# Will this change to a Trainium2 kernel pass its check?

The kernel runs 3 model parts in a row (gpt2xl, stablelm, starcoder3) on the 8 cores of one Trainium2 chip. It is written with Tile and Bass and kept as a source tree under src/, which a build step joins into one file. The check builds it, runs it in the instruction-level simulator with the race detector on, and compares the outputs with a reference. The source before the change passes.

## The change

~~~diff
--- a/src/schedule.py
+++ b/src/schedule.py
@@ -76,80 +76,88 @@
         up.run(m, s, 0, high, [(f,) for f in range(4)])
         mark = finish.run(m, s, (0, 1), low, c2.STATS, enter2.statistics(m, s))
         centred = enter2.centre(m, s, mark)
+        down2.residual(m, s, centred[0])
         up.run(m, s, 0, high, [(f,) for f in range(4, 7)])
         enter2.turn(m, s, centred, low[0])
     enter2.gather(m, x)
     exchanges.send_y0(m, x)
 def ahead(m, x):
     low, high = m.bank[0:4], m.bank[4:8]
-    block(m, x, 5, high)
-    block(m, x, 2, low, lambda s: project3.load(m, s))
+    block(m, x, 5, high, lambda s: project3.load(m, s))
     with section(m, "ahead") as s:
-        ready = ahead2.hidden(m, s, m.bank[4:7])
-        first = ahead2.down(m, s, 0, (m.bank[7], m.bank[0]), ready)
-        second = ahead2.down(m, s, 1, m.bank[1:3], ready)
+        zeros = down2.select(m, s, m.hidA, slice(0, 64))
+        ready = (*ahead2.hidden(m, s, m.bank[0:3]), zeros)
+        first = ahead2.down(m, s, 0, (m.bank[3], m.bank[4]), ready)
+        second = ahead2.down(m, s, 1, (m.bank[5], m.bank[6]), ready)
         first(s)
     enter3.gather_parts(m, x, 0)
     with section(m, "ahead_b") as s:
         second(s)
     enter3.gather_parts(m, x, 1)
-    block(m, x, 3, high, lambda s: enter3.selectors(m, s))
-    block(m, x, 4, low)
-    m.todo.add(hidden2.units(m, m.bank[5:8]) + down2.units(m, (m.bank[7], m.bank[5], m.bank[6])))
+    block(m, x, 2, low, lambda s: enter3.selectors(m, s))
+    m.todo.add(hidden2.units(m, m.bank[5:8]))
 def starcoder3_enter(m, x):
+    low, high = m.bank[0:4], m.bank[4:8]
     with section(m, "rows3") as s:
         mark = enter3.sums(m, s, m.bank[4])
-        weights(m, s, [(m.wo3, "starcoder3_w_o")])
         m.todo.fill(s)
         mark = enter3.spread(m, s, mark, m.bank[0])
         m.todo.fill(s)
         mark = enter3.centre(m, s, mark, m.bank[0])
         h3 = enter3.turn(m, s, mark, m.bank[1])
+        m.todo.fill(s)
         project3.run(m, s, h3, m.bank[2])
-def starcoder3_wait(m, x):
+        m.todo.flush(s)
     project3.scatter(m, x)
     down2.scatter_a(m, x)
+    block(m, x, 3, high)
+    block(m, x, 4, low)
+def starcoder3_attend(m, x):
+    past, new = m.bank[1:3], m.bank[3]
+    with section(m, "scores3") as s:
+        turned = rotary3.key(m, s)
+        q = rotary3.query(m, s, m.bank[0])
+        keys3.load(m, s, m.V3, "v_past", q)
+        weights(m, s, [(m.wo3, "starcoder3_w_o")])
+        m.todo.fill(s)
+        views, marks = scores3.past_scores(m, s, q, past)
+        m.todo.fill(s)
+        new_mark = scores3.new_scores(m, s, rotary3.key_columns(m, s, m.bank[4], turned), new)
+        m.todo.fill(s)
+        m.todo.flush(s)
+        m.act.tick(m.nc.scalar.activation(m.warm, m.minus_half, mybir.ActivationFunctionType.Exp))
+        s.last(m.act, m.warm, m.minus_half)
+    with section(m, "values3") as s:
+        mark = scores3.minus_max(m, s, views, marks, new_mark, new, past, m.bank[0])
+        warm.keep(m, s, m.bank[5], 3)
+        marks = scores3.exponentials(m, s, views, mark, new, past)
+        warm.keep(m, s, m.bank[5], 2)
+        values3.run(m, s, marks, m.bank[4], m.bank[0])
+    values3.gather(m, x)
     with section(m, "finish_b") as s:
         m.todo.fill(s, 2)
         finish.run(m, s, (2, 3, 4, 5), m.bank[0:4], c1.CHUNKS)
         m.todo.fill(s, 3)
     exchanges.gather_rest(m, x)
     exchanges.store_y0(m)
-    with section(m, "own3") as s:
-        enter3.own_columns(m, s)
-        m.stream.load(s, m.bo3w, [(m.bo3w, m.ins["starcoder3_b_o"][None, :].partition_broadcast(24))])
-        m.todo.fill(s, 3)
-def starcoder3_attend(m, x):
-    past, new = m.bank[1:3], m.bank[3]
-    with section(m, "scores3") as s:
-        turned = rotary3.key(m, s)
-        views, marks = scores3.past_scores(m, s, rotary3.query(m, s, m.bank[0]), past)
-        m.todo.fill(s)
-        new_mark = scores3.new_scores(m, s, rotary3.key_columns(m, s, m.bank[4], turned), new)
-        m.todo.flush(s)
-        m.act.tick(m.nc.scalar.activation(m.warm, m.minus_half, mybir.ActivationFunctionType.Exp))
-        s.last(m.act, m.warm, m.minus_half)
-        keys3.load(m, s, m.V3, "v_past", new_mark)
-    exchanges.store_rest(m)
-    with section(m, "values3") as s:
-        mark = scores3.minus_max(m, s, views, marks, new_mark, new, past, m.bank[0])
-        m.todo.fill(s)
-        marks = scores3.exponentials(m, s, views, mark, new, past)
-        m.todo.fill(s, 3)
-        values3.run(m, s, marks, m.bank[4], m.bank[0])
-        m.todo.flush(s)
-    values3.gather(m, x)
+def starcoder3_leave(m, x):
+    m.todo.add(down2.units(m, (m.bank[5], m.bank[6], m.bank[7])))
     for n in range(2):
+        with section(m, f"down2_{n}") as s:
+            if not n:
+                down2.select(m, s, m.hid2, slice(64, 192))
+                enter3.own_columns(m, s)
+                m.stream.load(s, m.bo3w, [(m.bo3w, m.ins["starcoder3_b_o"][None, :].partition_broadcast(24))])
+            m.todo.fill(s, 2)
+            m.todo.flush(s)
         down2.scatter_b(m, x, n)
-    with section(m, "warm3") as s:
-        warm.keep(m, s, m.bank[7], 8)
-def starcoder3_leave(m, x):
     with section(m, "output3") as s:
-        output3.run(m, s, m.bank[6])
+        output3.run(m, s, m.bank[4])
     output3.gather(m, x)
     with section(m, "finish2") as s:
         down2.finish(m, s, m.bank[0])
     down2.send(m, x)
+    exchanges.store_rest(m)
     output3.store(m)
     down2.store(m)
 def phase(m, sems, outs, *stages):
@@ -169,6 +177,6 @@
     phase(m, 3, m.h2T, gpt2xl_middle)
     gpt2xl_up(m)
     phase(m, 5, [*m.recv[0:2], m.h1T, m.y0all], gpt2xl_down)
-    phase(m, 8, [*m.recv[2:6], m.p16, m.p8], ahead, starcoder3_enter)
-    phase(m, 12, [m.recvA, m.recvB, m.q72, m.kn, m.vn, m.mixall, m.y0rest, m.y1a, m.y1b, m.y2], starcoder3_wait, starcoder3_attend, starcoder3_leave)
+    phase(m, 15, [*m.recv[2:6], m.p16, m.p8, m.q72, m.kn, m.vn, m.mixall, m.recvA, m.y0rest], ahead, starcoder3_enter, starcoder3_attend)
+    phase(m, 5, [m.recvB, m.y1a, m.y1b, m.y2], starcoder3_leave)
 
--- a/src/stablelm/ahead.py
+++ b/src/stablelm/ahead.py
@@ -1,7 +1,6 @@
 from concourse import mybir
 from src.common import flip, gemm
 from src.stablelm import config as c
-from src.stablelm.down import residual
 ACT = mybir.ActivationFunctionType
 ALU = mybir.AluOpType
 def tiles(m, s, weights, bank, first=0):
@@ -31,9 +30,8 @@
     s.last(m.dve, m.siluA, m.hidA, *(b.f32 for b in banks))
     return marks
 def down(m, s, n, banks, ready):
-    chains = [[(m.hidA[0:c.frows(f), f, :], m.wd2[0:c.frows(f), f, a:a + 512], 0) for f in range(c.FT)] + residual(m, slice(0, 64), a)
-              for a in (1024 * n, 1024 * n + 512)]
-    outs, mark = gemm.beside(m, s, c.NA, 512, banks, chains, ready[0], later={3: ready[1]})
+    chains = [[(m.hidA[0:c.drows(f), f, :], m.wd2[0:c.drows(f), f, a:a + 512]) for f in range(c.FT)] for a in (1024 * n, 1024 * n + 512)]
+    outs, mark = gemm.beside(m, s, c.NA, 512, banks, chains, ready[0], later={3: ready[1], 5: ready[2]})
     def follow(s):
         for g, line in enumerate((m.dve, m.act)):
             flip.copied(m, s, line, m.partA[n][:, 512 * g:512 * g + 512], outs[g], mark, banks[g])
--- a/src/stablelm/config.py
+++ b/src/stablelm/config.py
@@ -8,4 +8,6 @@
 STATS = [(0, 448), (448, 384), (832, 384), (1216, 384)]
 def frows(f):
     return min(128, FF - 128 * f)
+def drows(f):
+    return 128 if f < 5 else 96
 
--- a/src/stablelm/down.py
+++ b/src/stablelm/down.py
@@ -16,14 +16,20 @@
                 table[r, 16 + a, 64 + 16 * r + a] = 1
     t = m.nc.inline_tensor(table.astype(ml_dtypes.bfloat16), "t_selectors")
     m.stream.load(s, m.sel, [(m.sel[OWN, :], t[bass.ds(m.pid, 1)].rearrange("r p n -> (r p) n"))])
-def residual(m, cols, a):
-    sel, y, cut = m.sel[OWN, cols], m.y0[OWN, :], min(512, c.DIN - a)
-    return [(sel, y[:, a:a + cut], 0)] + ([(sel, y[:, 0:512 - cut], cut)] if cut < 512 else [])
+def residual(m, s, ready):
+    m.pool.wait(ready)
+    m.pool.tick(m.nc.gpsimd.tensor_copy(m.wd2[OWN, 5, 0:c.DIN], m.y0[OWN, :]))
+    m.pool.tick(m.nc.gpsimd.tensor_copy(m.wd2[OWN, 5, c.DIN:c.D], m.y0[OWN, 0:c.D - c.DIN]))
+    s.last(m.pool, m.wd2, m.y0)
+def select(m, s, hid, cols):
+    mark = m.pool.tick(m.nc.gpsimd.tensor_copy(hid[OWN, 5, :], m.sel[OWN, cols]))
+    s.last(m.pool, hid, m.sel)
+    return mark
 def chunk(m, n, bank, s):
     m.todo.flush(s)
     a, ps = 512 * n, bank.f32[:, 0:512]
-    pairs = [(m.hid2[0:c.frows(f), f, :], m.wd2[0:c.frows(f), f, a:a + 512], 0) for f in range(c.FT)]
-    mark = gemm.chain(m, s, ps, bank, pairs + residual(m, slice(64, 192), a), later={4: m.silu_free[0], 5: m.silu_free[1]})
+    pairs = [(m.hid2[0:c.drows(f), f, :], m.wd2[0:c.drows(f), f, a:a + 512]) for f in range(c.FT)]
+    mark = gemm.chain(m, s, ps, bank, pairs, later={4: m.silu_free[0], 5: m.silu_free[1]})
     return lambda s: flip.copied(m, s, (m.dve, m.act)[n % 2], m.part2[n // 2][:, a % 1024:a % 1024 + 512], ps, mark, bank)
 def units(m, banks):
     return [partial(chunk, m, n, banks[n % len(banks)]) for n in range(4)]
--- a/src/stablelm/plan.py
+++ b/src/stablelm/plan.py
@@ -11,15 +11,15 @@
     m.gained = p("gained", "E", 12288, [128, 256], F32)
     m.h1own = [p(f"h1own{j}", "G", 13952 + 512 * j, [128, c.KT, 16]) for j in range(2)]
     m.h1T = p("h1T", "E", 0, [128, 16, 256])
-    m.siluA = p("siluA", "F", 11136, [128, c.FT, c.NA], F32)
-    m.hidA = p("hidA", "B", 41504, [128, c.FT, c.NA])
+    m.siluA = p("siluA", "E", 8960, [128, c.FT, c.NA], F32)
+    m.hidA = p("hidA", "E", 8192, [128, c.FT, c.NA])
     m.partA = [p(f"partA{n}", "F", 2048 * n, [64, c.D // 2]) for n in range(2)]
     m.recvA = p("recvA", "F", 12672, [64, c.D])
-    m.hid2 = p("hid2", "G", 0, [128, c.FT, c.NB])
-    m.silu = [p(f"silu{i}", "G", 1536 + 512 * i, [128, c.NB], F32) for i in range(2)]
+    m.hid2 = p("hid2", "G", 5376, [128, c.FT, c.NB])
+    m.silu = [p(f"silu{i}", "G", 6912 + 512 * i, [128, c.NB], F32) for i in range(2)]
     m.part2 = [p(f"part2{n}", "B", 2048 * n, [128, 1024]) for n in range(2)]
-    m.recvB = p("recvB", "G", 2560, [128, c.D])
-    m.y1 = p("y1own", "G", 6656, [24, c.D])
+    m.recvB = p("recvB", "G", 0, [128, c.D])
+    m.y1 = p("y1own", "C", 0, [24, c.D])
     m.st2 = p("st2", "K", 1824, [96, 5, 6], F32)
     m.mv2 = p("mv2", "K", 2272, [96, 4], F32)
 
--- a/src/starcoder3/plan.py
+++ b/src/starcoder3/plan.py
@@ -4,10 +4,10 @@
     p = m.arena.place
     m.KT3 = p("KT3", "A", 24576, [128, c.PAIRS, c.NJ, 128])
     m.Kn = p("Kn", "E", 0, [128, c.PAIRS, c.NJ, 128])
-    m.V3 = p("V3", "E", 0, [128, c.PAIRS, c.NJ, 128])
+    m.V3 = p("V3", "B", 3584, [128, c.PAIRS, c.NJ, 128])
     m.w3 = p("w3", "B", 0, [128, c.KT, 448])
     m.w3s = p("w3s", "E", 13312, [128, 2, c.KT, 32])
-    m.b3w = p("b3w", "B", 42272, [24, 448])
+    m.b3w = p("b3w", "E", 10496, [24, 448])
     m.p16 = p("p16", "D", 12800, [128, c.DIN])
     m.p8 = p("p8", "D", 16896, [128, c.DIN // 2])
     m.wo3 = p("wo3", "B", 21504, [128, c.KT, 384])
@@ -32,8 +32,8 @@
     m.q72 = p("q72", "F", 16768, [72, 128], F32)
     m.kn = p("kn", "F", 17280, [3, 256], F32)
     m.vn = p("vn", "F", 18304, [3, 256], F32)
-    m.mixall = p("mixall", "B", 39936, [128, 8, 72])
-    m.y2 = p("y2", "E", 0, [24, 8, 384])
+    m.mixall = p("mixall", "B", 41504, [128, 8, 72])
+    m.y2 = p("y2", "E", 8192, [24, 8, 384])
     m.y3low = p("y3low", "H", 3712, [24, 384], F32)
     m.y3 = p("y3", "D", 0, [24, 384])
     m.x3own = p("x3own", "D", 1024, [24, 384])
~~~

## Review

Nothing has been printed beyond the change itself. The change moves tiles such as V3, hidA, hid2, recvB and mixall, and regroups phases. Which tile placements does src/ hold, and at which region offsets?

~~~text
$ grep -rnE 'p\(f?"|place\(' src
src/main.py:23:    tables.place(m)
src/main.py:24:    plan1.place(m)
src/main.py:25:    plan2.place(m)
src/main.py:26:    plan3.place(m)
src/starcoder3/plan.py:3:def place(m):
src/starcoder3/plan.py:5:    m.KT3 = p("KT3", "A", 24576, [128, c.PAIRS, c.NJ, 128])
src/starcoder3/plan.py:6:    m.Kn = p("Kn", "E", 0, [128, c.PAIRS, c.NJ, 128])
src/starcoder3/plan.py:7:    m.V3 = p("V3", "E", 0, [128, c.PAIRS, c.NJ, 128])
src/starcoder3/plan.py:8:    m.w3 = p("w3", "B", 0, [128, c.KT, 448])
src/starcoder3/plan.py:9:    m.w3s = p("w3s", "E", 13312, [128, 2, c.KT, 32])
src/starcoder3/plan.py:10:    m.b3w = p("b3w", "B", 42272, [24, 448])
src/starcoder3/plan.py:11:    m.p16 = p("p16", "D", 12800, [128, c.DIN])
src/starcoder3/plan.py:12:    m.p8 = p("p8", "D", 16896, [128, c.DIN // 2])
src/starcoder3/plan.py:13:    m.wo3 = p("wo3", "B", 21504, [128, c.KT, 384])
src/starcoder3/plan.py:14:    m.gb3 = p("gb3", "K", 1408, [128, 12, 4])
src/starcoder3/plan.py:15:    m.stage3 = p("stage3", "H", 1024, [12, 512])
src/starcoder3/plan.py:16:    m.pick8 = p("pick8", "K", 3808, [128, 48])
src/starcoder3/plan.py:22:    m.x3 = p("x3", "D", 12800, [128, 512])
src/starcoder3/plan.py:23:    m.xhat3 = p("xhat3", "D", 13824, [128, 512])
src/starcoder3/plan.py:24:    m.gained3 = p("gained3", "D", 14848, [128, c.KT, 24], F32)
src/starcoder3/plan.py:25:    m.h3T = p("h3T", "D", 17152, [128, c.KT, 24])
src/starcoder3/plan.py:26:    m.spread = [p("spread0", "G", 13952, [128, 2, 128], F32), p("spread1", "D", 18944, [128, 2, 128], F32)]
src/starcoder3/plan.py:27:    m.st3 = p("st3", "K", 1952, [128, 6], F32)
src/starcoder3/plan.py:28:    m.mv3 = p("mv3", "K", 2272, [128, 4], F32)
src/starcoder3/plan.py:29:    m.q3 = p("q3", "B", 0, [24, 448], F32)
src/starcoder3/plan.py:30:    m.q3low = p("q3low", "B", 1792, [24, 448], F32)
src/starcoder3/plan.py:32:    m.q72 = p("q72", "F", 16768, [72, 128], F32)
src/starcoder3/plan.py:33:    m.kn = p("kn", "F", 17280, [3, 256], F32)
src/starcoder3/plan.py:34:    m.vn = p("vn", "F", 18304, [3, 256], F32)
src/starcoder3/plan.py:35:    m.mixall = p("mixall", "B", 39936, [128, 8, 72])
src/starcoder3/plan.py:36:    m.y2 = p("y2", "E", 0, [24, 8, 384])
src/starcoder3/plan.py:37:    m.y3low = p("y3low", "H", 3712, [24, 384], F32)
src/starcoder3/plan.py:38:    m.y3 = p("y3", "D", 0, [24, 384])
src/starcoder3/plan.py:39:    m.x3own = p("x3own", "D", 1024, [24, 384])
src/starcoder3/plan.py:40:    m.turn = [p(f"turn{i}", "D", 6912 + 512 * i, [72, 128], F32) for i in range(2)]
src/starcoder3/plan.py:41:    m.turn += [p(f"turn{i}", "D", i * 1024, [3, 256], F32) for i in (2, 3)]
src/starcoder3/plan.py:42:    m.P3 = p("P3", "D", 4096, [128, c.NJ, c.NS])
src/starcoder3/plan.py:43:    m.pnew = p("pnew", "D", 5696, [3, 72])
src/starcoder3/plan.py:44:    m.mixT3 = p("mixT3", "D", 5856, [128, 72])
src/starcoder3/plan.py:45:    m.rs = p("rs", "D", 6016, [128, 72], F32)
(156 lines in all)
~~~

That listing stopped at 40 of 156 lines and gave the starcoder3 placements as far as rs. It did not give the other plans. Which placements does the gpt2xl plan make?

~~~text
$ grep -rnE '= \[?p\(f?"' src/gpt2xl
src/gpt2xl/plan.py:5:    m.hT = [p(f"hT{h}", "D", h * 9984, [128, c.KT, c.HALF]) for h in range(2)]
src/gpt2xl/plan.py:7:    m.h2T = [p(f"h2T{i}", "D", at, [128, 8, n, 48]) for i, (at, n) in enumerate(tiles)]
src/gpt2xl/plan.py:8:    m.recv = [p(f"recv{b}", "D", at, [128, c.D]) for b, at in enumerate((9984, 13184, 0, 3200, 6400, 9600))]
src/gpt2xl/plan.py:9:    m.wqk = [p(f"wqk{i}", "E", 3328 * i, [128, c.KT, 128]) for i in range(3)]
src/gpt2xl/plan.py:10:    m.wv = p("wv", "E", 9984, [128, c.KT, 192])
src/gpt2xl/plan.py:11:    m.w24 = p("w24", "E", 14976, [128, c.KT, 192])
src/gpt2xl/plan.py:12:    m.xt = [p(f"xt{b}", "A", 3200 * b, [128, c.D]) for b in range(c.BLOCKS)]
src/gpt2xl/plan.py:13:    m.xhat = [p(f"centred{i}", "F", 3072 + 3200 * i, [128, c.D]) for i in range(3)]
src/gpt2xl/plan.py:14:    m.PT = [p(f"PT{i}", "F", 7680 + 4608 * i, [128, 6, c.HALF]) for i in range(2)]
src/gpt2xl/plan.py:15:    m.mix = [p(f"mix{h}", "F", 16896 + 1536 * h, [128, 3, 192]) for h in range(2)]
src/gpt2xl/plan.py:16:    m.mixown = p("mixown", "F", 0, [96, 8, 192])
src/gpt2xl/plan.py:17:    m.mixT = p("mixT", "F", 4096, [128, c.KT, 96])
src/gpt2xl/plan.py:18:    m.xhat2 = p("xhat2", "F", 7680, [96, c.D])
src/gpt2xl/plan.py:19:    m.h2own = p("h2own", "F", 10880, [128, 2, c.KT, 48])
src/gpt2xl/plan.py:20:    m.part = [p(f"part{i}", "F", 4736 + 3200 * i, [128, c.D]) for i in range(2)]
src/gpt2xl/plan.py:21:    m.QT = [p(f"QT{h}", "G", 2304 * h, [128, c.SLOTS, c.HALF]) for h in range(2)]
src/gpt2xl/plan.py:22:    m.KTr = [p(f"KTr{h}", "G", 4608 + 2304 * h, [128, c.SLOTS, c.HALF]) for h in range(2)]
src/gpt2xl/plan.py:23:    m.V = p("V", "G", 9216, [128, c.BLOCKS, c.SLOTS, 65])
src/gpt2xl/plan.py:24:    m.hid = [p(f"hid{h}", "G", 5376 * h, [128, 6, c.HALF]) for h in range(2)]
src/gpt2xl/plan.py:25:    m.hid6 = [p(f"hid6{h}", "G", 5376 * h + 4608, [128, c.HALF]) for h in range(2)]
src/gpt2xl/plan.py:26:    m.y0 = p("y0own", "G", 10752, [96, c.D])
src/gpt2xl/plan.py:27:    m.xres = p("xres", "H", 0, [96, c.D], F32)
src/gpt2xl/plan.py:28:    m.wo = p("wo", "A", 0, [128, c.KT, c.D])
src/gpt2xl/plan.py:29:    m.wup = p("wup", "B", 0, [128, c.KT, c.FF])
src/gpt2xl/plan.py:30:    m.wdn = p("wdn", "B", 21504, [128, 6, c.D])
src/gpt2xl/plan.py:31:    m.wdn6 = p("wdn6", "B", 40704, [128, 400])
src/gpt2xl/plan.py:32:    m.wup6 = p("wup6", "F", 13408, [128, c.KT, 128])
src/gpt2xl/plan.py:33:    m.rowd = p("rowd", "G", 10752, [96, c.D])
src/gpt2xl/plan.py:34:    m.stage1 = p("stage1", "H", 0, [26, 128])
src/gpt2xl/plan.py:35:    m.stage1b = p("stage1b", "H", 256, [3, 128])
src/gpt2xl/plan.py:36:    m.stage1c = p("stage1c", "H", 512, [33, 128])
src/gpt2xl/plan.py:37:    m.st = [p(f"st{i}", "K", at, [128, 4, 6], F32) for i, at in enumerate((2304, 2112))]
src/gpt2xl/plan.py:38:    m.mv = [p(f"mv{i}", "K", at, [128, 4], F32) for i, at in enumerate((2400, 2208))]
src/gpt2xl/plan.py:39:    m.mx = [p(f"mx{i}", "K", at, [128, 3, 2], F32) for i, at in enumerate((1760, 1824))]
src/gpt2xl/plan.py:40:    m.negm = p("negm", "K", 2432, [128, c.SLOTS, c.BLOCKS])
src/gpt2xl/plan.py:41:    m.rinv = [p(f"rinv{i}", "K", at, [128, 3], F32) for i, at in enumerate((2496, 2240))]
src/gpt2xl/plan.py:42:    m.bv = p("bv", "K", 2528, [128, 192])
src/gpt2xl/plan.py:45:    m.xown = p("xown", "C", 0, [96, c.D])
src/gpt2xl/plan.py:46:    m.rowb = p("rowb", "C", 3200, [96, c.D])
src/gpt2xl/plan.py:47:    m.hTown = p("hTown", "C", 6400, [128, c.KT, 96])
(54 lines in all)
~~~

The listings showed placements only and did not show the stages around them. What does src/schedule.py import, and what is the order of its sections, scatters and gathers before the change, up to enter2.turn?

~~~text
$ cat -n src/schedule.py | sed -n '1,80p'
1	from concourse import mybir
2	from src.common import consts, exchange, warm
3	from src.common.lines import section
4	from src.common.stream import tiled
5	from src.gpt2xl import attention, down, exchanges, finish, front, head24, loads, norm2, pads, project, up, vectors
6	from src.gpt2xl import config as c1
7	from src.stablelm import ahead as ahead2
8	from src.stablelm import config as c2
9	from src.stablelm import down as down2
10	from src.stablelm import enter as enter2
11	from src.stablelm import hidden as hidden2
12	from src.starcoder3 import constants as constants3
13	from src.starcoder3 import enter as enter3
14	from src.starcoder3 import keys as keys3
15	from src.starcoder3 import output as output3
16	from src.starcoder3 import project as project3
17	from src.starcoder3 import rotary as rotary3
18	from src.starcoder3 import scores as scores3
19	from src.starcoder3 import values as values3
20	def weights(m, s, names, *after):
21	    for dst, name in names:
22	        m.stream.load(s, dst, tiled(dst, m.ins[name]), *after)
23	def prologue(m):
24	    front.start(m)
25	    vectors.first(m)
26	    consts.make(m)
27	    scratch = m.mixT.rearrange("p k t -> p (k t)")
28	    consts.pick(m, scratch[:, 0:128].rearrange("p (r a) -> p r a", r=8))
29	    constants3.pick8(m, scratch[:, 128:192].rearrange("p (r a) -> p r a", r=8))
30	    constants3.make(m)
31	    pads.first(m)
32	def gpt2xl_attention(m, x):
33	    head24.gather(m, x)
34	    state = ({}, {}, {})
35	    attention.run_a(m, state)
36	    exchanges.scatter_mix(m, x, 0)
37	    attention.run_b(m, state)
38	    exchanges.scatter_mix(m, x, 1)
39	    with section(m, "own") as s:
40	        project.residual(m, s)
41	        constants3.signed_sine(m, s)
42	    with section(m, "b_down") as s:
43	        loads.bias_down(m, s)
44	    with section(m, "head24") as s:
45	        head24.attend(m, s, m.bank[0:5])
46	def gpt2xl_middle(m, x):
47	    with section(m, "project") as s:
48	        mixT = project.turned(m, s, m.bank[0:2])
49	        keys3.load(m, s, m.Kn, "k_past", m.pe.mark())
50	        hidden2.gate_weights(m, s)
51	        pads.repeated(m, s)
52	        mark = project.multiply(m, s, mixT, m.bank[2:6])
53	        norm2.run(m, s, mark, m.bank[6:8] + m.bank[0:2])
54	    exchanges.gather_h2(m, x)
55	    with section(m, "keys") as s:
56	        norm2.with_bias(m, s)
57	        keys3.turn(m, s, m.bank[2:6])
58	def gpt2xl_up(m):
59	    def loads_of_the_next(mark):
60	        weights(m, s, [(m.wd2, "stablelm_w_down")], mark)
61	        hidden2.up_weights(m, s)
62	        down2.load_selectors(m, s)
63	    with section(m, "up1") as s:
64	        up.run(m, s, 1, m.bank[0:4], ((0, 1, 2, 3), (4, 5, 6)), loads_of_the_next)
65	def block(m, x, b, banks, before=None):
66	    with section(m, f"down{b}") as s:
67	        if before:
68	            before(s)
69	        down.run(m, s, b, banks)
70	    exchanges.scatter_part(m, x, b)
71	def gpt2xl_down(m, x):
72	    low, high = m.bank[0:4], m.bank[4:8]
73	    block(m, x, 0, high)
74	    block(m, x, 1, low)
75	    with section(m, "up0") as s:
76	        up.run(m, s, 0, high, [(f,) for f in range(4)])
77	        mark = finish.run(m, s, (0, 1), low, c2.STATS, enter2.statistics(m, s))
78	        centred = enter2.centre(m, s, mark)
79	        up.run(m, s, 0, high, [(f,) for f in range(4, 7)])
80	        enter2.turn(m, s, centred, low[0])
~~~

The change rewrites residual and adds select in stablelm down. What do the rest of src/stablelm/down.py, its scatters and its finish touch?

~~~text
$ cat -n src/stablelm/down.py | sed -n '1,70p'
1	from functools import partial
2	import ml_dtypes
3	import numpy as np
4	from concourse import bass, mybir
5	from src.common import flip, gemm
6	from src.common.consts import rows_of
7	from src.stablelm import config as c
8	ALU = mybir.AluOpType
9	OWN = slice(64, 96)
10	def load_selectors(m, s):
11	    table = np.zeros((8, 32, c.NA + c.NB), np.float32)
12	    for r in range(8):
13	        for a in range(16):
14	            table[r, a, 16 * r + a if r < 4 else 64 + 16 * r + a] = 1
15	            if r < 4:
16	                table[r, 16 + a, 64 + 16 * r + a] = 1
17	    t = m.nc.inline_tensor(table.astype(ml_dtypes.bfloat16), "t_selectors")
18	    m.stream.load(s, m.sel, [(m.sel[OWN, :], t[bass.ds(m.pid, 1)].rearrange("r p n -> (r p) n"))])
19	def residual(m, cols, a):
20	    sel, y, cut = m.sel[OWN, cols], m.y0[OWN, :], min(512, c.DIN - a)
21	    return [(sel, y[:, a:a + cut], 0)] + ([(sel, y[:, 0:512 - cut], cut)] if cut < 512 else [])
22	def chunk(m, n, bank, s):
23	    m.todo.flush(s)
24	    a, ps = 512 * n, bank.f32[:, 0:512]
25	    pairs = [(m.hid2[0:c.frows(f), f, :], m.wd2[0:c.frows(f), f, a:a + 512], 0) for f in range(c.FT)]
26	    mark = gemm.chain(m, s, ps, bank, pairs + residual(m, slice(64, 192), a), later={4: m.silu_free[0], 5: m.silu_free[1]})
27	    return lambda s: flip.copied(m, s, (m.dve, m.act)[n % 2], m.part2[n // 2][:, a % 1024:a % 1024 + 512], ps, mark, bank)
28	def units(m, banks):
29	    return [partial(chunk, m, n, banks[n % len(banks)]) for n in range(4)]
30	def scatter_a(m, x):
31	    for n in range(2):
32	        x.scatter(m.recvA[:, 1024 * n:1024 * n + 1024], m.partA[n], "R (S a) n -> S (R a) n")
33	def scatter_b(m, x, n):
34	    x.scatter(m.recvB[:, 1024 * n:1024 * n + 1024], m.part2[n], "R (S a) n -> S (R a) n")
35	def finish(m, s, bank):
36	    m.pe.wait(*bank.freed)
37	    for k, (lhsT, src) in enumerate(((m.pick8[0:64, 16:48], m.recvA), (rows_of(m, 8, 32), m.recvB))):
38	        for g in range(4):
39	            inst = m.nc.tensor.matmul(bank.f32[32 * g:32 * g + 32, :], lhsT, src[:, 512 * g:512 * g + 512], start=not k, stop=k == 1,
40	                                      tile_position=(0, 32 * g))
41	    mark = m.pe.tick(inst)
42	    s.last(m.pe, m.pick, m.pick8, m.recvA, m.recvB, bank.f32)
43	    marks = [flip.copied(m, s, (m.dve, m.act)[g % 2], m.y1[:, 512 * g:512 * g + 512], bank.f32[32 * g:32 * g + 24, :], mark, bank)
44	             for g in range(4)]
45	    bank.freed = tuple(marks)
46	def send(m, x):
47	    for dst, rows in ((m.y1a, slice(0, 8)), (m.y1b, slice(8, 24))):
48	        x.gather(dst, m.y1[rows, :], "R a n -> S (R a) n")
49	def store(m):
50	    for to, src in ((0, m.y1a), (64, m.y1b[64:128, :]), (128, m.y1b[0:64, :])):
51	        m.nc.sync.dma_start(m.outs[1][to:to + 64, :], src, cond=m.pid == 0, max_dma_last_dim=2048)
~~~

The change moves hid2 from G 0 and silu from G 1536. Which rows of hid2 does src/stablelm/hidden.py write, on which engines, and how is silu_free made?

~~~text
$ cat -n src/stablelm/hidden.py | sed -n '1,70p'
1	from functools import partial
2	from concourse import mybir
3	from src.common import gemm
4	from src.common.stream import tiled
5	from src.stablelm import config as c
6	ACT = mybir.ActivationFunctionType
7	ALU = mybir.AluOpType
8	def gate_weights(m, s):
9	    m.stream.load(s, m.wg, tiled(m.wg, m.ins["stablelm_w_gate"][:, 0:640]))
10	def up_weights(m, s):
11	    g, u = m.ins["stablelm_w_gate"], m.ins["stablelm_w_up"]
12	    m.stream.load(s, m.wu, tiled(m.wu, u[:, 0:640]))
13	    m.stream.load(s, m.wgu, tiled(m.wgu[:, :, 0:64], g[:, 640:704]) + tiled(m.wgu[:, :, 64:128], u[:, 640:704]))
14	def units(m, banks):
15	    chains = [(f, up) for f in range(c.FT) for up in (False, True)][:2 * c.FT - 1]
16	    return [partial(chain, m, f, up, banks[n % len(banks)]) for n, (f, up) in enumerate(chains)]
17	def chain(m, f, up, bank, s):
18	    w, cols = (m.wgu, slice(0, 128)) if f == 5 else (m.wu if up else m.wg, slice(128 * f, 128 * f + 128))
19	    ps, tmp, r = bank.f32[:, 0:c.NB], m.silu[f % 2], c.frows(f)
20	    mark = gemm.chain(m, s, ps, bank, [(w[:, k, cols], m.h1T[:, 4:12, 16 * k:16 * k + 16]) for k in range(c.KT)])
21	    def follow(s):
22	        if not up:
23	            m.act.wait(mark, *m.silu_free[f % 2])
24	            m.silu_ready[f % 2] = m.act.tick(m.nc.scalar.activation(tmp[0:r, :], ps[0:r, :], ACT.Silu))
25	            bank.freed = (m.silu_ready[f % 2],)
26	            s.last(m.act, bank.f32, tmp)
27	        if up or f == 5:
28	            m.dve.wait(mark, m.silu_ready[f % 2])
29	            for here, there in ((slice(0, 64), slice(64, 128)), (slice(64, 128), slice(0, 64))):
30	                inst = m.nc.vector.tensor_tensor(m.hid2[0:r, f, there], tmp[0:r, here], ps[128 - r:128, here], ALU.mult)
31	            d = m.dve.tick(inst)
32	            bank.freed, m.silu_free[f % 2] = (d,), (d,)
33	            s.last(m.dve, bank.f32, tmp, m.hid2)
34	    return follow
~~~

hidden.py printed DVE writes of hid2 with r rows and set silu_free to the DVE mark, while starcoder3_leave in the change drops the pool mark that select returns for hid2. Hazard: chunk reads hid2 block 5 unordered. The printed hidden.py and down.py did not show how gemm.chain uses later. Which waits does gemm.chain put before the matmul of block 5, and does beside treat later={5: ...} the same way?

~~~text
$ cat -n src/common/gemm.py | sed -n '1,60p'
1	from concourse import mybir
2	def chain(m, s, out, bank, pairs, *ready, later=None):
3	    m.pe.wait(*ready, *bank.freed)
4	    n = len(pairs)
5	    for k, (lhsT, rhs, *at) in enumerate(pairs):
6	        m.pe.wait(*(later or {}).get(k, ()))
7	        to = out[:, at[0]:at[0] + rhs.shape[-1]] if at else out
8	        inst = m.nc.tensor.matmul(to, lhsT, rhs, start=k == 0, stop=k == n - 1)
9	    mark = m.pe.tick(inst)
10	    _listed(m, s, [bank], pairs)
11	    return mark
12	def _listed(m, s, banks, pairs):
13	    seen = set()
14	    for t in (*(bank.f32 for bank in banks), *(t for pair in pairs for t in pair[:2])):
15	        if t.tensor.name not in seen:
16	            seen.add(t.tensor.name)
17	            s.last(m.pe, t)
18	def twins(m, s, rows, cols, bank, pairs, *ready, later=None):
19	    parts = [bank.f32[a:a + rows, 0:cols] for a in (0, 64)]
20	    m.pe.wait(*ready, *bank.freed)
21	    n = len(pairs)
22	    for k, (lhsT, rhs) in enumerate(pairs):
23	        m.pe.wait((later or {}).get(k))
24	        inst = m.nc.tensor.matmul(parts[k % 2], lhsT, rhs, start=k < 2, stop=k >= n - 2, tile_position=(0, 64 * (k % 2)))
25	    mark = m.pe.tick(inst)
26	    _listed(m, s, [bank], pairs)
27	    return parts, mark
28	def beside(m, s, rows, cols, banks, chains, *ready, later=None):
29	    outs = [bank.f32[a:a + rows, 0:cols] for bank, a in zip(banks, (0, 64))]
30	    m.pe.wait(*ready, *banks[0].freed, *banks[1].freed)
31	    for k in range(max(map(len, chains))):
32	        m.pe.wait((later or {}).get(k))
33	        for g in range(2):
34	            for lhsT, rhs, *at in chains[g][k:k + 1]:
35	                a = at[0] if at else 0
36	                inst = m.nc.tensor.matmul(outs[g][:, a:a + rhs.shape[-1]], lhsT, rhs, start=k == 0, stop=k == len(chains[g]) - 1,
37	                                          tile_position=(lhsT.start_partition(), 64 * g))
38	    mark = m.pe.tick(inst)
39	    _listed(m, s, banks, [*chains[0], *chains[1]])
40	    return outs, mark
41	def summed(m, s, out, low, high, tmp, mark, bank):
42	    m.act.wait(mark)
43	    a = m.act.tick(m.nc.scalar.copy(tmp, low))
44	    m.dve.wait(a)
45	    d = m.dve.tick(m.nc.vector.tensor_tensor(out, tmp, high, mybir.AluOpType.add))
46	    bank.freed = (a, d)
47	    s.last(m.act, tmp, bank.f32)
48	    s.last(m.dve, out, tmp, bank.f32)
~~~

gemm.chain waits on later, bank.freed and ready. In section down2_0 chunk's later names no pool mark for hid2 block 5. Does enter3.own_columns in src/starcoder3/enter.py order PE after the pool?

~~~text
$ cat -n src/starcoder3/enter.py | sed -n '1,80p'
1	from concourse import bass, mybir
2	from src.common import norm
3	from src.common.consts import rows_of
4	from src.starcoder3 import config as c
5	ALU = mybir.AluOpType
6	def gather_parts(m, x, n):
7	    x.gather(m.p16[:, 1024 * n:1024 * n + 1024], m.partA[n][1:33:2, :], "R p n -> S (R p) n")
8	    x.gather(m.p8[64 * n:64 * n + 64, :], m.partA[n][33:49:2, :], "R p n -> S (R p) n")
9	def selectors(m, s):
10	    for n, to in enumerate(m.spread):
11	        src = m.ident[:, 64 * n:64 * n + 64].rearrange("p (g t) -> p g t", g=2).unsqueeze(2).to_broadcast([128, 2, 4, 32])
12	        m.dve.tick(m.nc.vector.tensor_copy(to.rearrange("p g (h t) -> p g h t", h=4), src))
13	    s.last(m.dve, *m.spread, m.ident)
14	def sums(m, s, bank):
15	    m.pe.wait(*bank.freed)
16	    for g in range(4):
17	        m.nc.tensor.matmul(bank.f32[c.quadrant(g), :], rows_of(m, 0, 32), m.p16[:, 512 * g:512 * g + 512], start=True, stop=False,
18	                           tile_position=(0, 32 * g))
19	    for g in range(4):
20	        half, a = slice(g // 2 * 64, g // 2 * 64 + 64), g % 2 * 512
21	        inst = m.nc.tensor.matmul(bank.f32[c.quadrant(g), :], m.pick8[half, 0:32], m.p8[half, a:a + 512], start=False, stop=True,
22	                                  tile_position=(g // 2 * 64, 32 * g))
23	    mark = m.pe.tick(inst)
24	    s.last(m.pe, m.p16, m.p8, m.pick, m.pick8, bank.f32)
25	    m.act.wait(mark)
26	    a = m.act.tick(m.nc.scalar.copy(m.x3[64:128, :], bank.f32[64:128, :]))
27	    m.dve.wait(mark)
28	    d = m.dve.tick(m.nc.vector.tensor_copy(m.x3[0:64, :], bank.f32[0:64, :]))
29	    bank.freed = (a, d)
30	    m.dve.wait(a, d)
31	    mark = m.dve.tick(m.nc.vector.bn_stats(m.st3, m.x3))
32	    s.last(m.act, m.x3, bank.f32)
33	    s.last(m.dve, m.x3, m.st3, bank.f32)
34	    return mark
35	def spread(m, s, mark, bank):
36	    m.pe.wait(mark, *bank.freed)
37	    at = 0
38	    for g, n in enumerate((2, 2, 1, 1)):
39	        out, src = bank.f32[:, at:at + 6 * n].rearrange("p (i n) -> p i n", n=6), m.st3.unsqueeze(1).to_broadcast([128, n, 6])
40	        inst, at = m.nc.tensor.matmul(out, m.spread[g // 2][:, g % 2, :], src, start=not g, stop=False, skip_group_check=True), at + 6 * n
41	    mark = m.pe.tick(inst)
42	    s.last(m.pe, *m.spread, m.st3, bank.f32)
43	    return mark
44	def centre(m, s, mark, bank):
45	    m.dve.wait(mark)
46	    mark = m.dve.tick(m.nc.vector.bn_aggr(m.mv3[:, 0:2], bank.f32[:, 0:36].rearrange("p (i n) -> p i n", n=6)))
47	    bank.freed = (mark,)
48	    s.last(m.dve, m.mv3, bank.f32)
49	    root, _ = norm.scales(m, s, m.mv3, c.EPS, mark, bias=False)
50	    return norm.centred(m, s, m.dve, m.xhat3, m.x3, m.mv3, root)
51	def own_columns(m, s):
52	    whole = m.stream.load(s, m.x3w, [(m.x3w[:, 512 * g:512 * g + 512], m.x3[c.tokens(g % 4), :]) for g in range(6)], reads=(m.x3,))
53	    m.stream.load(s, m.x3own, [(m.x3own, m.x3w[:, bass.ds(m.pid * 384, 384)])], whole, reads=(m.x3w,))
54	def turn(m, s, ready, bank):
55	    nc = m.nc
56	    xhat = m.xhat3.rearrange("t (p j) -> t j p", j=4)
57	    m.pe.wait(ready, *bank.freed)
58	    for j in range(4):
59	        inst = nc.tensor.transpose(bank.bf16[:, 128 * j:128 * j + 128], xhat[:, j, :], m.ident)
60	    m.dve.wait(m.pe.tick(inst))
61	    s.last(m.pe, m.xhat3, m.ident, bank.f32)
62	    ps = bank.bf16[:, 0:512].rearrange("p (j g t) -> p g j t", j=4, g=4)
63	    marks = []
64	    for g in (0, 2, 4):
65	        gain, bias = (m.gb3[:, v + g:v + g + 2, :].unsqueeze(3).to_broadcast([128, 2, 4, c.T]) for v in (0, 6))
66	        wide = lambda t: t[:, 4 * g:4 * g + 8, :].rearrange("p (g j) t -> p g j t", j=4)
67	        mark = m.dve.tick(nc.vector.tensor_tensor(wide(m.gained3), ps[:, g % 4:g % 4 + 2, :, 0:c.T], gain, ALU.mult))
68	        m.dve.wait(mark)
69	        marks.append(m.dve.tick(nc.vector.tensor_tensor(wide(m.h3T), wide(m.gained3), bias, ALU.add)))
70	    bank.freed = (mark,)
71	    s.last(m.dve, bank.f32, m.gained3, m.h3T, m.gb3)
72	    return marks
~~~

own_columns makes SP loads only, so it gives PE no pool wait. A second hazard: recv[2] to recv[5] lie at D 0 to 12800, and turn and P3 lie there too. Does src/starcoder3/rotary.py write turn in scores3?

~~~text
$ cat -n src/starcoder3/rotary.py | sed -n '1,60p'
1	from concourse import mybir
2	ALU = mybir.AluOpType
3	def turned(m, s, line, out, src, n, tmps, *ready):
4	    v, h = line.e, src.shape[1]
5	    t1, t2 = (t[0:n, 0:h * 128].rearrange("p (h b e) -> p h b e", h=h, b=2) for t in tmps)
6	    line.wait(*ready)
7	    v.tensor_tensor(t1, src, m.cosb[0:n, :].unsqueeze(1).unsqueeze(2).to_broadcast([n, h, 2, 64]), ALU.mult)
8	    for b in range(2):
9	        mark = line.tick(v.tensor_tensor(t2[:, :, b, :], src[:, :, 1 - b, :], m.ss[0:n, b, :].unsqueeze(1).to_broadcast([n, h, 64]), ALU.mult))
10	    line.wait(mark)
11	    mark = line.tick(v.tensor_tensor(out, t1, t2, ALU.add))
12	    s.last(line, out, src, m.cosb, m.ss, *tmps)
13	    return mark
14	def query(m, s, bank):
15	    halves = lambda t: t.rearrange("p (h b e) -> p h b e", h=1, b=2)
16	    q = turned(m, s, m.dve, halves(m.qr), halves(m.q72), 72, m.turn[0:2])
17	    tp = bank.bf16[:, 0:72]
18	    m.pe.wait(q, *bank.freed)
19	    m.dve.wait(m.pe.tick(m.nc.tensor.transpose(tp, m.qr, m.ident[0:72, 0:72])))
20	    s.last(m.pe, m.qr, m.ident, bank.f32)
21	    for g in range(2):
22	        dst = m.qT3.rearrange("p (g t r h) -> p g t r h", g=2, t=3, r=4)[:, g]
23	        mark = m.dve.tick(m.nc.vector.tensor_copy(dst, tp[:, 36 * g:36 * g + 36].rearrange("p (r t h) -> p t r h", r=4, t=3)))
24	    bank.freed = (mark,)
25	    s.last(m.dve, m.qT3, bank.f32)
26	    return mark
27	def key(m, s):
28	    halves = lambda t: t.rearrange("p (h b e) -> p h b e", h=2, b=2)
29	    m.pool.tick(m.nc.gpsimd.tensor_copy(m.vnb, m.vn))
30	    s.last(m.pool, m.vnb, m.vn)
31	    return turned(m, s, m.pool, halves(m.kr), halves(m.kn), 3, m.turn[2:4])
32	def key_columns(m, s, bank, ready):
33	    tp = bank.bf16
34	    m.pe.wait(ready, *bank.freed)
35	    for g in range(2):
36	        inst = m.nc.tensor.transpose(tp[:, 4 * g:4 * g + 3], m.kr[:, 128 * g:128 * g + 128], m.ident[0:3, 0:3])
37	    m.act.wait(m.pe.tick(inst))
38	    s.last(m.pe, m.kr, m.ident, bank.f32)
39	    mark = m.act.tick(m.nc.scalar.copy(m.kT3, tp[:, 0:8].rearrange("p (g t) -> p g t", g=2)[:, :, 0:3]))
40	    bank.freed = (mark,)
41	    s.last(m.act, m.kT3, bank.f32)
42	    return mark
~~~

The change moves the finish.run of blocks 2 to 5 behind values3. Which tiles does src/gpt2xl/finish.py read in that section, and with which waits?

~~~text
$ cat -n src/gpt2xl/finish.py | sed -n '1,50p'
1	from concourse import mybir
2	from src.common import gemm
3	from src.common.consts import rows_of
4	from src.gpt2xl import config as c
5	ALU = mybir.AluOpType
6	def run(m, s, blocks, banks, chunks, after=None):
7	    lo, n = 16 * c.place(blocks[0]), 16 * len(blocks)
8	    for i in range(0, len(chunks), 2):
9	        pair, use = chunks[i:i + 2], [banks[(i + g) % len(banks)] for g in range(2)]
10	        chains = [[(rows_of(m, 16 * j, n), m.recv[b][:, a:a + size]) for j, b in enumerate(blocks)] for a, size in pair]
11	        outs, read = gemm.beside(m, s, n, 512, use, chains)
12	        for g, (a, size) in enumerate(pair):
13	            m.dve.wait(read)
14	            out, x = m.y0[lo:lo + n, a:a + size], m.xres[lo:lo + n, a:a + size]
15	            mark = m.dve.tick(m.nc.vector.tensor_tensor(out, x, outs[g][:, 0:size], ALU.add))
16	            use[g].freed = (mark,)
17	            s.last(m.dve, use[g].f32, m.xres, m.y0)
18	            if after:
19	                mark = after(i + g, a, size, mark)
20	    return mark
~~~

rotary.py writes turn[2:4] on the pool and finish.run reads recv[2] whole. Which simulator or Tile lines check reads of bytes that another tensor now owns?

~~~text
$ grep -rnE 'another tensor|other tensor'"'"'?s|overwritten by|stale (read|bytes|data)|owner of|clobber' lib/concourse
(library or docs, not printed)
~~~

The search pointed to lib/concourse/bass_interp_rust.pyi line 462, where a read of bytes that belong to another tensor raises by default. What do the lines around it say about ownership?

~~~text
$ cat -n lib/concourse/bass_interp_rust.pyi | sed -n '440,500p'
(library or docs, not printed)
~~~

The comment at bass_interp_rust.pyi lines 461 to 463 describes a check, on by default, under which reading bytes that are unwritten, or that another tensor wrote last, raises. The pool writes of turn are seen in rotary.py; the place of P3 and mixT3 writers and any other readers of recv were not shown. Where in src/ are recv, turn, P3, y0rest and the recv scatter named?

~~~text
$ grep -rnE 'm\.recv\b|m\.recv\[|m\.turn|m\.P3|m\.pnew|m\.mixT3|m\.rs\b|y0rest|m\.collective|DIN =|^NJ|^D =|NS =|NJ =|alloc_sbuf_tensor_at' src
src/starcoder3/config.py:1:T, D, DIN = 24, 3072, 2048
src/starcoder3/config.py:4:PAIRS, NJ = 6, 11
src/starcoder3/config.py:5:NS = 72
src/starcoder3/values.py:9:    pairs = [(m.ones, m.P3[:, j, :]) for j in range(c.NJ)] + [(m.ones[0:3, :], m.pnew)]
src/starcoder3/values.py:11:    rs = m.dve.tick(nc.vector.reciprocal(m.rs, total.f32[:, 0:72]))
src/starcoder3/values.py:17:            nc.tensor.matmul(out[:, cols], m.V3[:, a, j, :], m.P3[:, j, cols], start=j == 0, stop=False)
src/starcoder3/values.py:19:        inst = nc.tensor.matmul(out[:, cols], m.vnb[:, g:g + 128], m.pnew[:, cols], start=False, stop=True)
src/starcoder3/values.py:21:    mark = m.dve.tick(nc.vector.tensor_tensor(m.mixT3, out[:, 0:72], m.rs, ALU.mult))
src/starcoder3/values.py:24:    s.last(m.dve, m.mixT3, m.rs, mix.f32)
src/starcoder3/values.py:26:    x.gather(m.mixall, m.mixT3, "R p n -> S p R n")
src/starcoder3/plan.py:40:    m.turn = [p(f"turn{i}", "D", 6912 + 512 * i, [72, 128], F32) for i in range(2)]
src/starcoder3/plan.py:41:    m.turn += [p(f"turn{i}", "D", i * 1024, [3, 256], F32) for i in (2, 3)]
src/starcoder3/plan.py:42:    m.P3 = p("P3", "D", 4096, [128, c.NJ, c.NS])
src/starcoder3/plan.py:43:    m.pnew = p("pnew", "D", 5696, [3, 72])
src/starcoder3/plan.py:44:    m.mixT3 = p("mixT3", "D", 5856, [128, 72])
src/starcoder3/plan.py:45:    m.rs = p("rs", "D", 6016, [128, 72], F32)
src/starcoder3/scores.py:57:        out.append(m.act.tick(nc.scalar.activation(m.P3[:, 7 * i:7 * i + n, :], views[i], ACT.Exp, scale=c.SCALE)))
src/starcoder3/scores.py:61:    out.append(m.act.tick(nc.scalar.activation(m.pnew, ps, ACT.Exp, scale=c.SCALE)))
src/starcoder3/scores.py:64:    s.last(m.act, m.P3, m.pnew, new.f32, *(b.f32 for b in past))
src/starcoder3/rotary.py:16:    q = turned(m, s, m.dve, halves(m.qr), halves(m.q72), 72, m.turn[0:2])
src/starcoder3/rotary.py:31:    return turned(m, s, m.pool, halves(m.kr), halves(m.kn), 3, m.turn[2:4])
src/schedule.py:171:    phase(m, 5, [*m.recv[0:2], m.h1T, m.y0all], gpt2xl_down)
src/schedule.py:172:    phase(m, 8, [*m.recv[2:6], m.p16, m.p8], ahead, starcoder3_enter)
src/schedule.py:173:    phase(m, 12, [m.recvA, m.recvB, m.q72, m.kn, m.vn, m.mixall, m.y0rest, m.y1a, m.y1b, m.y2], starcoder3_wait, starcoder3_attend, starcoder3_leave)
src/common/arena.py:34:        t = self.nc.alloc_sbuf_tensor_at(name, list(shape), dtype, offset=self.base + start)[:]
src/common/tables.py:18:    m.y0rest = m.nc.dram_tensor("y0rest", [512, 1600], BF16)[:, :]
src/gpt2xl/exchanges.py:11:    x.scatter(m.recv[b], m.part[b % 2], "R (S a) n -> S (R a) n")
src/gpt2xl/exchanges.py:19:    x.gather(m.y0rest, m.y0[0:64, :], "R (i a) n -> S (i R a) n", i=4)
src/gpt2xl/exchanges.py:21:    m.nc.sync.dma_start(m.outs[0][256:768, :], m.y0rest, cond=m.pid == 0, max_dma_last_dim=1600)
src/gpt2xl/plan.py:8:    m.recv = [p(f"recv{b}", "D", at, [128, c.D]) for b, at in enumerate((9984, 13184, 0, 3200, 6400, 9600))]
src/gpt2xl/finish.py:10:        chains = [[(rows_of(m, 16 * j, n), m.recv[b][:, a:a + size]) for j, b in enumerate(blocks)] for a, size in pair]
src/stablelm/config.py:1:T, D, DIN = 192, 2048, 1600
~~~

The grep confirmed P3, pnew, mixT3, rs and turn inside D 0 to 12800 and showed recv read at finish.py line 10. The printed offsets put turn2, P3 and turn0 inside recv[2] to recv[4], whose read now comes later. The open question is which report the check gives: the foreign bytes in recv, the unordered hid2 rows, or neither.

## Verdict

1. The change moves finish_b, which reads recv[2] to recv[5] (finish.py line 10), from before scores3 to after values3.
2. Before, the sums of blocks 2 to 5 were read before attention reused zone D. starcoder3/plan.py lines 40 to 45 are not moved.
3. gpt2xl/plan.py line 8 puts recv[2] at D 0 to 3200, recv[3] at 3200 to 6400, recv[4] at 6400 to 9600. turn2 starts at 2048, P3 at 4096, turn0 at 6912. rotary.key writes turn2 on the pool in scores3, and scores.py line 57 writes P3 on ACT in values3. An order between the sections cannot restore the bytes. The simulator's stub, lines 461 to 463, says that by default a read of bytes that another tensor wrote last raises. This should fire first, likely at PE's read of recv[2] in finish_b.
4. Second hazard, later: in down2_0 select writes hid2[64:96, 5, :] on the pool and returns a mark that starcoder3_leave drops. chunk's later names silu_free, which hidden.py sets from DVE. own_columns adds SP loads only. This likely is a data race, but down2_0 comes after finish_b.
5. Closed: hidA has its pool mark in later 5; V3 ends at B 3584 + 6*11*128*2 = 20480, below wo3 at 21504.
6. Open: semaphore limits for 15 slots and Tile's treatment of overlapping placed tensors were not read. Neither looks likelier than step 3.

Forecast: bad read.

## The check

~~~text
tile_stack_gpt2xl_stablelm_starcoder3.py: 46 modules, 1825 lines
E   concourse.bass_interp.WorkerFailure: Worker process crashed during simulation: 1 (exit code 1), 2 (exit code 1), 3 (exit code 1), 4 (exit code 1), 5 (exit code 1), 6 (exit code 1), 7 (exit code 1), 8 (exit code 1)
E   Worker 1 raised RuntimeError: Attempt to read data for sbuf tensor timed_kernel/recv3_113 (id: 26) accessed memory that's potentially conflicting with
E     - timed_kernel/turn3_249 (debug: Some(OpDebugInfo(OpDebugInfoData { op_name: None, tensorizer_id: None, filename: Some("tile_stack_gpt2xl_stablelm_starcoder3.py"), lineno: Some(37), bass_funcname: Some("common_arena__Arena.place"), kernel_name: Some("test_tile_stack_gpt2xl_stablelm_starcoder3:timed_kernel"), 
E    [len(self.mem_ids) = 183]
E   caused by RuntimeError: in instruction I-3524: OpDebugInfo(OpDebugInfoData { op_name: None, tensorizer_id: None, filename: Some("tile_stack_gpt2xl_stablelm_starcoder3.py"), lineno: Some(443), bass_funcname: Some("common_gemm__beside"), kernel_name: Some("test_tile_stack_gpt2xl_stablelm_starcoder3:timed_kernel"), 
E   (The other workers' errors are in this exception's `raised`, and on stderr.)
1 failed
~~~

## Finding the cause

The answer was bad read: PE in gemm.beside read recv3 where turn3 wrote last. Both are placed in D, at 3200 and 3072. Which further tiles does src/starcoder3/plan.py place in D?

~~~text
$ cat -n src/starcoder3/plan.py | sed -n '1,70p'
1	from src.common.arena import BF16, F32
2	from src.starcoder3 import config as c
3	def place(m):
4	    p = m.arena.place
5	    m.KT3 = p("KT3", "A", 24576, [128, c.PAIRS, c.NJ, 128])
6	    m.Kn = p("Kn", "E", 0, [128, c.PAIRS, c.NJ, 128])
7	    m.V3 = p("V3", "B", 3584, [128, c.PAIRS, c.NJ, 128])
8	    m.w3 = p("w3", "B", 0, [128, c.KT, 448])
9	    m.w3s = p("w3s", "E", 13312, [128, 2, c.KT, 32])
10	    m.b3w = p("b3w", "E", 10496, [24, 448])
11	    m.p16 = p("p16", "D", 12800, [128, c.DIN])
12	    m.p8 = p("p8", "D", 16896, [128, c.DIN // 2])
13	    m.wo3 = p("wo3", "B", 21504, [128, c.KT, 384])
14	    m.gb3 = p("gb3", "K", 1408, [128, 12, 4])
15	    m.stage3 = p("stage3", "H", 1024, [12, 512])
16	    m.pick8 = p("pick8", "K", 3808, [128, 48])
17	    enter(m, p)
18	    attention(m, p)
19	def enter(m, p):
20	    m.x3w = m.nc.dram_tensor("x3w", [c.T, c.D], BF16)[:, :]
21	    m.arena.whole[m.x3w.tensor.name] = m.x3w
22	    m.x3 = p("x3", "D", 12800, [128, 512])
23	    m.xhat3 = p("xhat3", "D", 13824, [128, 512])
24	    m.gained3 = p("gained3", "D", 14848, [128, c.KT, 24], F32)
25	    m.h3T = p("h3T", "D", 17152, [128, c.KT, 24])
26	    m.spread = [p("spread0", "G", 13952, [128, 2, 128], F32), p("spread1", "D", 18944, [128, 2, 128], F32)]
27	    m.st3 = p("st3", "K", 1952, [128, 6], F32)
28	    m.mv3 = p("mv3", "K", 2272, [128, 4], F32)
29	    m.q3 = p("q3", "B", 0, [24, 448], F32)
30	    m.q3low = p("q3low", "B", 1792, [24, 448], F32)
31	def attention(m, p):
32	    m.q72 = p("q72", "F", 16768, [72, 128], F32)
33	    m.kn = p("kn", "F", 17280, [3, 256], F32)
34	    m.vn = p("vn", "F", 18304, [3, 256], F32)
35	    m.mixall = p("mixall", "B", 41504, [128, 8, 72])
36	    m.y2 = p("y2", "E", 8192, [24, 8, 384])
37	    m.y3low = p("y3low", "H", 3712, [24, 384], F32)
38	    m.y3 = p("y3", "D", 0, [24, 384])
39	    m.x3own = p("x3own", "D", 1024, [24, 384])
40	    m.turn = [p(f"turn{i}", "D", 6912 + 512 * i, [72, 128], F32) for i in range(2)]
41	    m.turn += [p(f"turn{i}", "D", i * 1024, [3, 256], F32) for i in (2, 3)]
42	    m.P3 = p("P3", "D", 4096, [128, c.NJ, c.NS])
43	    m.pnew = p("pnew", "D", 5696, [3, 72])
44	    m.mixT3 = p("mixT3", "D", 5856, [128, 72])
45	    m.rs = p("rs", "D", 6016, [128, 72], F32)
46	    m.vnb = p("vnb", "D", 6400, [3, 256])
47	    m.qr = p("qr", "D", 7936, [72, 128])
48	    m.kr = p("kr", "D", 9984, [3, 256])
49	    m.qT3 = p("qT3", "D", 10496, [128, 72])
50	    m.kT3 = p("kT3", "D", 10656, [128, 2, 3])
51	    m.mx3 = [p(f"mx3{i}", "D", 10688 + 160 * i, [128, 72]) for i in range(3)]
52	    m.snb = p("snb", "D", 11168, [3, 72])
53	    m.diag = p("diag", "D", 11328, [72, 72])
54	    m.neg72 = p("neg72", "D", 11488, [72, 1], F32)
55	    m.bo3w = p("bo3w", "D", 11520, [24, 384])
56	    m.mixc = p("mixc", "D", 14848, [128, 24, 24])
57	    m.cosb = p("cosb", "K", 3040, [72, 64])
58	    m.sinb = p("sinb", "K", 3168, [72, 64])
59	    m.ss = p("ss", "K", 3296, [72, 2, 64], F32)
60	    m.mask3 = p("mask3", "K", 3904, [3, 2, 3, 12])
~~~

The message named turn3 and recv3, both in D. Which placements over the whole of src/ name zone D, including those that the truncated listing did not reach?

~~~text
$ grep -rnE '"D",' src
src/starcoder3/plan.py:11:    m.p16 = p("p16", "D", 12800, [128, c.DIN])
src/starcoder3/plan.py:12:    m.p8 = p("p8", "D", 16896, [128, c.DIN // 2])
src/starcoder3/plan.py:22:    m.x3 = p("x3", "D", 12800, [128, 512])
src/starcoder3/plan.py:23:    m.xhat3 = p("xhat3", "D", 13824, [128, 512])
src/starcoder3/plan.py:24:    m.gained3 = p("gained3", "D", 14848, [128, c.KT, 24], F32)
src/starcoder3/plan.py:25:    m.h3T = p("h3T", "D", 17152, [128, c.KT, 24])
src/starcoder3/plan.py:26:    m.spread = [p("spread0", "G", 13952, [128, 2, 128], F32), p("spread1", "D", 18944, [128, 2, 128], F32)]
src/starcoder3/plan.py:38:    m.y3 = p("y3", "D", 0, [24, 384])
src/starcoder3/plan.py:39:    m.x3own = p("x3own", "D", 1024, [24, 384])
src/starcoder3/plan.py:40:    m.turn = [p(f"turn{i}", "D", 6912 + 512 * i, [72, 128], F32) for i in range(2)]
src/starcoder3/plan.py:41:    m.turn += [p(f"turn{i}", "D", i * 1024, [3, 256], F32) for i in (2, 3)]
src/starcoder3/plan.py:42:    m.P3 = p("P3", "D", 4096, [128, c.NJ, c.NS])
src/starcoder3/plan.py:43:    m.pnew = p("pnew", "D", 5696, [3, 72])
src/starcoder3/plan.py:44:    m.mixT3 = p("mixT3", "D", 5856, [128, 72])
src/starcoder3/plan.py:45:    m.rs = p("rs", "D", 6016, [128, 72], F32)
src/starcoder3/plan.py:46:    m.vnb = p("vnb", "D", 6400, [3, 256])
src/starcoder3/plan.py:47:    m.qr = p("qr", "D", 7936, [72, 128])
src/starcoder3/plan.py:48:    m.kr = p("kr", "D", 9984, [3, 256])
src/starcoder3/plan.py:49:    m.qT3 = p("qT3", "D", 10496, [128, 72])
src/starcoder3/plan.py:50:    m.kT3 = p("kT3", "D", 10656, [128, 2, 3])
src/starcoder3/plan.py:51:    m.mx3 = [p(f"mx3{i}", "D", 10688 + 160 * i, [128, 72]) for i in range(3)]
src/starcoder3/plan.py:52:    m.snb = p("snb", "D", 11168, [3, 72])
src/starcoder3/plan.py:53:    m.diag = p("diag", "D", 11328, [72, 72])
src/starcoder3/plan.py:54:    m.neg72 = p("neg72", "D", 11488, [72, 1], F32)
src/starcoder3/plan.py:55:    m.bo3w = p("bo3w", "D", 11520, [24, 384])
src/starcoder3/plan.py:56:    m.mixc = p("mixc", "D", 14848, [128, 24, 24])
src/gpt2xl/plan.py:5:    m.hT = [p(f"hT{h}", "D", h * 9984, [128, c.KT, c.HALF]) for h in range(2)]
src/gpt2xl/plan.py:7:    m.h2T = [p(f"h2T{i}", "D", at, [128, 8, n, 48]) for i, (at, n) in enumerate(tiles)]
src/gpt2xl/plan.py:8:    m.recv = [p(f"recv{b}", "D", at, [128, c.D]) for b, at in enumerate((9984, 13184, 0, 3200, 6400, 9600))]
~~~

The message named the read in gemm.beside. A move of P3, pnew, mixT3 and rs must hold from their first write to their last read. What do the scores in src/starcoder3/scores.py read and write?

~~~text
$ cat -n src/starcoder3/scores.py | sed -n '1,66p'
1	from concourse import mybir
2	from src.starcoder3 import config as c
3	ACT = mybir.ActivationFunctionType
4	ALU = mybir.AluOpType
5	AX = mybir.AxisListType
6	SPLIT = (7, 4)
7	def past_scores(m, s, ready, past):
8	    marks, views = [], []
9	    m.pe.wait(ready)
10	    for i, n in enumerate(SPLIT):
11	        view = past[i].f32[:, 0:72 * n].rearrange("p (j n) -> p j n", n=72)
12	        m.pe.wait(*past[i].freed)
13	        for j in range(n):
14	            for a in range(c.PAIRS):
15	                inst = m.nc.tensor.matmul(view[:, j, 12 * a:12 * a + 12], m.KT3[:, a, 7 * i + j, :], m.qT3[:, 12 * a:12 * a + 12],
16	                                          start=j == 0 and a == 0, stop=False, skip_group_check=True)
17	        marks.append(m.pe.tick(inst))
18	        views.append(view)
19	    s.last(m.pe, m.KT3, m.qT3, *(b.f32 for b in past))
20	    return views, marks
21	def new_scores(m, s, ready, new):
22	    nc = m.nc
23	    m.pe.wait(ready, *new.freed)
24	    for g in range(2):
25	        nc.tensor.matmul(new.f32[0:3, 36 * g:36 * g + 36], m.kT3[:, g, :], m.qT3[:, 36 * g:36 * g + 36], start=not g, stop=False,
26	                         skip_group_check=True)
27	    mark = m.pe.tick(nc.tensor.matmul(new.f32[0:3, 0:72], m.ident[0:3, 0:3], m.mask3.rearrange("p g t h -> p (g t h)"),
28	                                      start=False, stop=False, skip_group_check=True))
29	    s.last(m.pe, m.qT3, m.kT3, m.ident, m.mask3, new.f32)
30	    return mark
31	def minus_max(m, s, views, marks, new_mark, new, past, turn):
32	    nc, v = m.nc, m.nc.vector
33	    m.act.wait(new_mark)
34	    snb = m.act.tick(nc.scalar.copy(m.snb, new.f32[0:3, 0:72]))
35	    s.last(m.act, m.snb, new.f32)
36	    for i in range(2):
37	        m.dve.wait(marks[i])
38	        mark = m.dve.tick(v.tensor_reduce(m.mx3[i], views[i].rearrange("p j n -> p n j"), AX.X, ALU.max))
39	    m.dve.wait(mark)
40	    mark = m.dve.tick(v.tensor_tensor(m.mx3[2], m.mx3[0], m.mx3[1], ALU.max))
41	    m.pe.wait(snb, mark, *turn.freed)
42	    nc.tensor.transpose(turn.bf16[0:72, 0:128], m.mx3[2], m.ident)
43	    m.dve.wait(m.pe.tick(nc.tensor.transpose(turn.bf16[0:72, 128:131], m.snb, m.ident[0:3, 0:3])))
44	    mark = m.dve.tick(v.tensor_reduce(m.neg72, turn.bf16[0:72, 0:131], AX.X, ALU.max, negate=True))
45	    turn.freed = (mark,)
46	    m.dve.wait(mark)
47	    mark = m.dve.tick(v.tensor_scalar(m.diag, m.ident[0:72, 0:72], m.neg72, None, ALU.mult))
48	    s.last(m.pe, m.mx3[2], m.snb, m.ident, turn.f32)
49	    s.last(m.dve, m.neg72, m.diag, m.ident, turn.f32, *m.mx3, *(b.f32 for b in past))
50	    return mark
51	def exponentials(m, s, views, mark, new, past):
52	    nc, out = m.nc, []
53	    m.pe.wait(mark)
54	    for i, n in enumerate(SPLIT):
55	        m.act.wait(m.pe.tick(nc.tensor.matmul(views[i], m.ones[0:72, :], m.diag.unsqueeze(1).to_broadcast([72, n, 72]),
56	                                              start=False, stop=True, skip_group_check=True)))
57	        out.append(m.act.tick(nc.scalar.activation(m.P3[:, 7 * i:7 * i + n, :], views[i], ACT.Exp, scale=c.SCALE)))
58	        past[i].freed = (out[-1],)
59	    ps = new.f32[0:3, 0:72]
60	    m.act.wait(m.pe.tick(nc.tensor.matmul(ps, m.ones[0:72, 0:3], m.diag, start=False, stop=True, skip_group_check=True)))
61	    out.append(m.act.tick(nc.scalar.activation(m.pnew, ps, ACT.Exp, scale=c.SCALE)))
62	    new.freed = (out[-1],)
63	    s.last(m.pe, m.ones, m.diag, new.f32, *(b.f32 for b in past))
64	    s.last(m.act, m.P3, m.pnew, new.f32, *(b.f32 for b in past))
65	    return out
~~~

The message showed recv3 only at PE's read. values3 uses P3, pnew, mixT3 and rs by the earlier grep. Which lines of src/starcoder3/values.py read them, and what does the gather send?

~~~text
$ cat -n src/starcoder3/values.py | sed -n '1,30p'
1	from concourse import mybir
2	from src.common import gemm
3	from src.starcoder3 import config as c
4	ALU = mybir.AluOpType
5	def run(m, s, marks, total, mix):
6	    nc = m.nc
7	    out = mix.f32
8	    m.pe.wait(*marks, *mix.freed)
9	    pairs = [(m.ones, m.P3[:, j, :]) for j in range(c.NJ)] + [(m.ones[0:3, :], m.pnew)]
10	    m.dve.wait(gemm.chain(m, s, total.f32[:, 0:72], total, pairs))
11	    rs = m.dve.tick(nc.vector.reciprocal(m.rs, total.f32[:, 0:72]))
12	    total.freed = (rs,)
13	    s.last(m.dve, total.f32)
14	    for a in range(c.PAIRS):
15	        cols = slice(12 * a, 12 * a + 12)
16	        for j in range(c.NJ):
17	            nc.tensor.matmul(out[:, cols], m.V3[:, a, j, :], m.P3[:, j, cols], start=j == 0, stop=False)
18	        g = 128 * (a // 3)
19	        inst = nc.tensor.matmul(out[:, cols], m.vnb[:, g:g + 128], m.pnew[:, cols], start=False, stop=True)
20	    m.dve.wait(m.pe.tick(inst), rs)
21	    mark = m.dve.tick(nc.vector.tensor_tensor(m.mixT3, out[:, 0:72], m.rs, ALU.mult))
22	    mix.freed = (mark,)
23	    s.last(m.pe, m.V3, m.vnb, mix.f32)
24	    s.last(m.dve, m.mixT3, m.rs, mix.f32)
25	def gather(m, x):
26	    x.gather(m.mixall, m.mixT3, "R p n -> S p R n")
~~~

The scratch in zone D is to move above recv[5]. Where over src/ are x3, xhat3, gained3, h3T, spread, p16 and p8 read, so that their last use can be set against scores3?

~~~text
$ grep -rnE 'm\.(x3|xhat3|gained3|h3T|spread|p16|p8)\b' src
src/starcoder3/project.py:17:    pairs = [(m.ident[0:24, 0:24], m.b3w)] + [(m.h3T[:, k, :], m.w3[:, k, :]) for k in range(c.KT)]
src/starcoder3/plan.py:11:    m.p16 = p("p16", "D", 12800, [128, c.DIN])
src/starcoder3/plan.py:12:    m.p8 = p("p8", "D", 16896, [128, c.DIN // 2])
src/starcoder3/plan.py:22:    m.x3 = p("x3", "D", 12800, [128, 512])
src/starcoder3/plan.py:23:    m.xhat3 = p("xhat3", "D", 13824, [128, 512])
src/starcoder3/plan.py:24:    m.gained3 = p("gained3", "D", 14848, [128, c.KT, 24], F32)
src/starcoder3/plan.py:25:    m.h3T = p("h3T", "D", 17152, [128, c.KT, 24])
src/starcoder3/plan.py:26:    m.spread = [p("spread0", "G", 13952, [128, 2, 128], F32), p("spread1", "D", 18944, [128, 2, 128], F32)]
src/starcoder3/enter.py:7:    x.gather(m.p16[:, 1024 * n:1024 * n + 1024], m.partA[n][1:33:2, :], "R p n -> S (R p) n")
src/starcoder3/enter.py:8:    x.gather(m.p8[64 * n:64 * n + 64, :], m.partA[n][33:49:2, :], "R p n -> S (R p) n")
src/starcoder3/enter.py:10:    for n, to in enumerate(m.spread):
src/starcoder3/enter.py:13:    s.last(m.dve, *m.spread, m.ident)
src/starcoder3/enter.py:17:        m.nc.tensor.matmul(bank.f32[c.quadrant(g), :], rows_of(m, 0, 32), m.p16[:, 512 * g:512 * g + 512], start=True, stop=False,
src/starcoder3/enter.py:21:        inst = m.nc.tensor.matmul(bank.f32[c.quadrant(g), :], m.pick8[half, 0:32], m.p8[half, a:a + 512], start=False, stop=True,
src/starcoder3/enter.py:24:    s.last(m.pe, m.p16, m.p8, m.pick, m.pick8, bank.f32)
src/starcoder3/enter.py:26:    a = m.act.tick(m.nc.scalar.copy(m.x3[64:128, :], bank.f32[64:128, :]))
src/starcoder3/enter.py:28:    d = m.dve.tick(m.nc.vector.tensor_copy(m.x3[0:64, :], bank.f32[0:64, :]))
src/starcoder3/enter.py:31:    mark = m.dve.tick(m.nc.vector.bn_stats(m.st3, m.x3))
src/starcoder3/enter.py:32:    s.last(m.act, m.x3, bank.f32)
src/starcoder3/enter.py:33:    s.last(m.dve, m.x3, m.st3, bank.f32)
src/starcoder3/enter.py:40:        inst, at = m.nc.tensor.matmul(out, m.spread[g // 2][:, g % 2, :], src, start=not g, stop=False, skip_group_check=True), at + 6 * n
src/starcoder3/enter.py:42:    s.last(m.pe, *m.spread, m.st3, bank.f32)
src/starcoder3/enter.py:50:    return norm.centred(m, s, m.dve, m.xhat3, m.x3, m.mv3, root)
src/starcoder3/enter.py:52:    whole = m.stream.load(s, m.x3w, [(m.x3w[:, 512 * g:512 * g + 512], m.x3[c.tokens(g % 4), :]) for g in range(6)], reads=(m.x3,))
src/starcoder3/enter.py:56:    xhat = m.xhat3.rearrange("t (p j) -> t j p", j=4)
src/starcoder3/enter.py:61:    s.last(m.pe, m.xhat3, m.ident, bank.f32)
src/starcoder3/enter.py:67:        mark = m.dve.tick(nc.vector.tensor_tensor(wide(m.gained3), ps[:, g % 4:g % 4 + 2, :, 0:c.T], gain, ALU.mult))
src/starcoder3/enter.py:69:        marks.append(m.dve.tick(nc.vector.tensor_tensor(wide(m.h3T), wide(m.gained3), bias, ALU.add)))
src/starcoder3/enter.py:71:    s.last(m.dve, bank.f32, m.gained3, m.h3T, m.gb3)
src/schedule.py:180:    phase(m, 15, [*m.recv[2:6], m.p16, m.p8, m.q72, m.kn, m.vn, m.mixall, m.recvA, m.y0rest], ahead, starcoder3_enter, starcoder3_attend)
~~~

The source showed attention scratch placed inside recv[2:6], P3 read by PE in values3, and D free above x3's end, 12800 + 512*2 = 13824, once rows3 ends. The patch also orders hid2's pool rows before PE. Does the kernel then pass, or does another report appear?

The message names PE's read of recv3 in gemm.beside, with bytes last written through turn3. recv3 starts at D 3200 (gpt2xl/plan.py line 8), and turn3 covers D 3072 to 4096 (starcoder3/plan.py line 41). rotary.key writes turn3 on the pool in scores3. The change moved finish_b in src/schedule.py behind values3, so recv[2:6] is still to be read while attention writes its scratch there. The tiles of plan.py lines 40 to 54 all lie in D 2048 to 11492, inside recv[2:6]. They move to D above 13824, dead after rows3, and to E above 14336, beyond the end of y2. In down2_0 the mark of select for hid2 was also dropped, so PE now waits for it.

~~~diff
--- a/src/schedule.py
+++ b/src/schedule.py
@@ -145,7 +145,7 @@
     for n in range(2):
         with section(m, f"down2_{n}") as s:
             if not n:
-                down2.select(m, s, m.hid2, slice(64, 192))
+                m.pe.wait(down2.select(m, s, m.hid2, slice(64, 192)))
                 enter3.own_columns(m, s)
                 m.stream.load(s, m.bo3w, [(m.bo3w, m.ins["starcoder3_b_o"][None, :].partition_broadcast(24))])
             m.todo.fill(s, 2)
--- a/src/starcoder3/plan.py
+++ b/src/starcoder3/plan.py
@@ -37,21 +37,21 @@
     m.y3low = p("y3low", "H", 3712, [24, 384], F32)
     m.y3 = p("y3", "D", 0, [24, 384])
     m.x3own = p("x3own", "D", 1024, [24, 384])
-    m.turn = [p(f"turn{i}", "D", 6912 + 512 * i, [72, 128], F32) for i in range(2)]
-    m.turn += [p(f"turn{i}", "D", i * 1024, [3, 256], F32) for i in (2, 3)]
-    m.P3 = p("P3", "D", 4096, [128, c.NJ, c.NS])
-    m.pnew = p("pnew", "D", 5696, [3, 72])
-    m.mixT3 = p("mixT3", "D", 5856, [128, 72])
-    m.rs = p("rs", "D", 6016, [128, 72], F32)
-    m.vnb = p("vnb", "D", 6400, [3, 256])
-    m.qr = p("qr", "D", 7936, [72, 128])
-    m.kr = p("kr", "D", 9984, [3, 256])
-    m.qT3 = p("qT3", "D", 10496, [128, 72])
-    m.kT3 = p("kT3", "D", 10656, [128, 2, 3])
-    m.mx3 = [p(f"mx3{i}", "D", 10688 + 160 * i, [128, 72]) for i in range(3)]
-    m.snb = p("snb", "D", 11168, [3, 72])
-    m.diag = p("diag", "D", 11328, [72, 72])
-    m.neg72 = p("neg72", "D", 11488, [72, 1], F32)
+    m.turn = [p(f"turn{i}", "D", 13824 + 512 * i, [72, 128], F32) for i in range(2)]
+    m.turn += [p(f"turn{i}", "D", 12800 + 1024 * i, [3, 256], F32) for i in (2, 3)]
+    m.P3 = p("P3", "D", 16896, [128, c.NJ, c.NS])
+    m.pnew = p("pnew", "D", 18496, [3, 72])
+    m.mixT3 = p("mixT3", "D", 18656, [128, 72])
+    m.rs = p("rs", "D", 18816, [128, 72], F32)
+    m.vnb = p("vnb", "E", 14336, [3, 256])
+    m.qr = p("qr", "E", 14848, [72, 128])
+    m.kr = p("kr", "E", 15104, [3, 256])
+    m.qT3 = p("qT3", "E", 15616, [128, 72])
+    m.kT3 = p("kT3", "E", 15776, [128, 2, 3])
+    m.mx3 = [p(f"mx3{i}", "E", 15808 + 160 * i, [128, 72]) for i in range(3)]
+    m.snb = p("snb", "E", 16288, [3, 72])
+    m.diag = p("diag", "E", 16448, [72, 72])
+    m.neg72 = p("neg72", "E", 16608, [72, 1], F32)
     m.bo3w = p("bo3w", "D", 11520, [24, 384])
     m.mixc = p("mixc", "D", 14848, [128, 24, 24])
     m.cosb = p("cosb", "K", 3040, [72, 64])
~~~

The foreign bytes in recv[3] should be gone, since no attention scratch lies in D 0 to 12800 before finish_b reads there. The hid2 rows should be ordered by the new PE wait. The kernel likely passes; a remaining risk is an order between sections that was not read.

~~~text
tile_stack_gpt2xl_stablelm_starcoder3.py: 46 modules, 1825 lines
Relative error of output 0 in the simulator: 3.959e-03
Relative error of output 1 in the simulator: 5.808e-03
Relative error of output 2 in the simulator: 6.412e-03
1 passed
~~~

The fix was run again with one part left out at a time (lines of the changed kernel):
- src/schedule.py:148: needed; without it: E   concourse.bass_interp.WorkerFailure: Worker process crashed during simulation: 1 (exit code 1), 2 (exit code 1), 4 (exit code 1), 5 (exit code 1)
- src/starcoder3/plan.py:40: needed; without it: E   concourse.bass_interp.WorkerFailure: Worker process crashed during simulation: 1 (exit code 1), 2 (exit code 1), 3 (exit code 1), 4 (exit code 1), 5 (exit code 1), 6 (exit code 1), 7 (exit code 1)

## Why

The change moved finish_b in src/schedule.py from before scores3 to after values3, but left the attention scratch in D 2048 to 11492, inside recv[2:6]. recv3 starts at D 3200 and turn3 covers D 3072 to 4096, so rotary.key wrote turn3 over bytes of recv3 that finish.run still had to read. The first run stopped at that read in gemm.beside, naming recv3 and turn3.

The passing version keeps finish_b late and moves that scratch elsewhere. It also makes PE wait for select's pool mark on hid2. With either part left out the run crashed, but those printed lines name no tile or race, so the hid2 mechanism rests on the source.

Here, recv[2:6] held when finish_b read it before scratch reused its bytes, or when scratch lay elsewhere, and failed when scratch was written there first.

Read before the verdict: src/schedule.py:1-80, src/stablelm/down.py:1-70, src/stablelm/hidden.py:1-70, src/common/gemm.py:1-60, src/starcoder3/enter.py:1-80, src/starcoder3/rotary.py:1-60, src/gpt2xl/finish.py:1-50, lib/concourse/bass_interp_rust.pyi:440-500.
